# Will this change to a Trainium2 kernel pass its check?

The kernel runs 3 model parts in a row (dino, conformer, roberta) on the 8 cores of one Trainium2 chip. It is written with Tile and Bass and kept as a source tree under src/, which a build step joins into one file. The check builds it, runs it in the instruction-level simulator with the race detector on, and compares the outputs with a reference. The source before the change passes.

## The change

~~~diff
--- a/src/roberta/layers.py
+++ b/src/roberta/layers.py
@@ -6,11 +6,11 @@
 from src.roberta.plan import PAIRS
 from src.roberta.start import start
 from src.roberta.steps import (
-    A, ACT, add, B, down, down_both, exp_table, f_add, f_read, f_residual, f_root, f_scale, f_turn, own_z, POOL, read,
+    A, ACT, add, B, down, down_both, exp_table, f_add, f_read, f_residual, f_root, f_scale, f_turn, first_residual, own_z, POOL, read,
     residual, root, scale, send_down, Steps, turn, w,
 )
 def begin_B(layer):
-    return (own_z(B, 1), own_z(B, 0)) if layer == 0 else (own_z(B, 1),)
+    return (first_residual(B), own_z(B, 1), own_z(B, 0)) if layer == 0 else (own_z(B, 1),)
 def _ffn(k, steps, layer):
     ffn, scratch = steps.ffn, k.consts.scratch
     if layer == 0:
--- a/src/roberta/orders.py
+++ b/src/roberta/orders.py
@@ -11,12 +11,11 @@
     S(A, 1), top(A, 1), S(A, 0), own("w_v", 2), own("w_v", 3), own_out("w_v", on=ACT), peer("w_v", 0),
     peer("w_v", 1), turn_top(A, 1), top(A, 0), turn_top(A, 0), copy_top(A, 0), S(B, 0), top(B, 0), ST(A, 0),
     exps(A, 0), copy_top(A, 1, on=ACT), peer("w_v", 2), peer("w_v", 3), peer_out("w_v", on=ACT), ST(A, 1),
-    exps(A, 1), S(B, 1), PV(A, 0), first_residual(A), first_residual(B),
-    mix(A, 0), turn_top(B, 0), copy_top(B, 0), PV(A, 1), turn_mix(A, 0), copy_mix(A, 0, on=ACT),
+    exps(A, 1), S(B, 1), PV(A, 0), mix(A, 0), turn_top(B, 0), copy_top(B, 0), PV(A, 1), turn_mix(A, 0), copy_mix(A, 0, on=ACT),
     ST(B, 0), exps(B, 0), mix(A, 1), turn_mix(A, 1), copy_mix(A, 1), O(A, 0, 0), O(A, 0, 1),
     send_O(A, 0, on=ACT), O(A, 2, 0), O(A, 2, 1), send_O(A, 2, on=ACT), top(B, 1), turn_top(B, 1),
-    O(A, 3, 0), copy_top(B, 1), own_z(A, 0), own_z(A, 2), ST(B, 1), exps(B, 1), PV(B, 0), O(A, 3, 1), mix(B, 0), send_O(A, 3, on=ACT),
-    own_z(A, 3), turn_mix(B, 0), copy_mix(B, 0, on=ACT), PV(B, 1), mix(B, 1), add(A, 0), w(28), norm_columns, turn_mix(B, 1),
+    O(A, 3, 0), copy_top(B, 1), first_residual(A), own_z(A, 0), own_z(A, 2), ST(B, 1), exps(B, 1), PV(B, 0),
+    O(A, 3, 1), mix(B, 0), send_O(A, 3, on=ACT), own_z(A, 3), turn_mix(B, 0), copy_mix(B, 0, on=ACT), PV(B, 1), mix(B, 1), add(A, 0), w(28), norm_columns, turn_mix(B, 1),
     copy_mix(B, 1, on=ACT), O(B, 1, 0), O(B, 1, 1), send_O(B, 1, on=ACT), add(A, 2), add(A, 3), root(A, on=ACT),
     O(B, 0, 0), O(B, 0, 1), send_O(B, 0, on=ACT), gelu_table, scale(A, 0), warm(2), turn(A, 0), scale(A, 1), turn(A, 1),
     read(A, 4, on=ACT), turn(A, 2), read(A, 0), read(A, 6), read(A, 1), read(A, 7), read(A, 2), read(A, 3),
@@ -38,9 +37,8 @@
         Q_out(B, 1, on=ACT), PV(A, 1), mix(A, 1), turn_mix(A, 0), copy_mix(A, 0, on=ACT), ST(B, 0), exps(B, 0),
         S(B, 1), turn_mix(A, 1), copy_mix(A, 1), O(A, 0, 0), O(A, 0, 1), send_O(A, 0, on=ACT),
         O(A, 2, 0), O(A, 2, 1), send_O(A, 2, on=ACT), top(B, 1), turn_top(B, 1), O(A, 3, 0),
-        copy_top(B, 1), own_z(A, 0), own_z(A, 2), ST(B, 1), exps(B, 1), PV(B, 0), O(A, 3, 1), mix(B, 0), send_O(A, 3, on=ACT), own_z(A, 3), add(A, 0),
-        turn_mix(B, 0), copy_mix(B, 0, on=ACT),
-        warm(1), PV(B, 1), mix(B, 1), warm(1), turn_mix(B, 1), copy_mix(B, 1, on=ACT), add(A, 2),
+        copy_top(B, 1), own_z(A, 0), own_z(A, 2), ST(B, 1), exps(B, 1), PV(B, 0), O(A, 3, 1), mix(B, 0),
+        send_O(A, 3, on=ACT), own_z(A, 3), add(A, 0), turn_mix(B, 0), copy_mix(B, 0, on=ACT), warm(1), PV(B, 1), mix(B, 1), warm(1), turn_mix(B, 1), copy_mix(B, 1, on=ACT), add(A, 2),
         add(A, 3), root(A, on=ACT), scale(A, 0), scale(A, 1), O(B, 1, 0), O(B, 1, 1), send_O(B, 1, on=ACT), gelu_table,
         O(B, 0, 0), O(B, 0, 1), turn(A, 0), turn(A, 1), turn(A, 2), read(A, 0), send_OR(B, 0), w(behind_B), read(A, 1),
         read(A, 6), read(A, 2), read(A, 7), read(A, 4, on=ACT), read(A, 5, on=ACT), read(A, 3), up1(A),
~~~

## Review

The change moves first_residual(A) and first_residual(B) later in layer 0; B's moves into begin_B of layers.py. Where is first_residual defined, and which lines of src/ name it or begin_B?

~~~text
$ grep -rnE 'first_residual|begin_B|own_z' src
src/roberta/layers.py:9:    A, ACT, add, B, down, down_both, exp_table, f_add, f_read, f_residual, f_root, f_scale, f_turn, own_z, POOL, read,
src/roberta/layers.py:12:def begin_B(layer):
src/roberta/layers.py:13:    return (own_z(B, 1), own_z(B, 0)) if layer == 0 else (own_z(B, 1),)
src/roberta/layers.py:23:    steps(residual(A), *begin_B(layer), add(B, 0), add(B, 1), root(B, on=on), scale(B, 0), scale(B, 1))
src/roberta/layers.py:44:    steps(residual(A), *begin_B(NL - 1), add(B, 0), add(B, 1), root(B, on=POOL), scale(B, 0), scale(B, 1))
src/roberta/start.py:79:def first_residual(k, X):
src/roberta/steps.py:6:from src.roberta.start import first_residual as make_first_residual
src/roberta/steps.py:33:first_residual = step(lambda s, X, on: make_first_residual(s.k, X))
src/roberta/steps.py:44:own_z, _ = both_norms(lambda norm, ch, on: norm.begin(ch))
src/roberta/orders.py:3:    f_turn, first_residual, gelu, gelu_table, K, K_out, mix, norm_columns, O, own, own_out, peer, peer_out, POOL,
src/roberta/orders.py:4:    own_z, PV, Q, Q_out, read, root, S, scale, send_down, send_O, send_OR, ST, top, turn, turn_mix, turn_top, up1, up2,
src/roberta/orders.py:14:    exps(A, 1), S(B, 1), PV(A, 0), first_residual(A), first_residual(B),
src/roberta/orders.py:18:    O(A, 3, 0), copy_top(B, 1), own_z(A, 0), own_z(A, 2), ST(B, 1), exps(B, 1), PV(B, 0), O(A, 3, 1), mix(B, 0), send_O(A, 3, on=ACT),
src/roberta/orders.py:19:    own_z(A, 3), turn_mix(B, 0), copy_mix(B, 0, on=ACT), PV(B, 1), mix(B, 1), add(A, 0), w(28), norm_columns, turn_mix(B, 1),
src/roberta/orders.py:41:        copy_top(B, 1), own_z(A, 0), own_z(A, 2), ST(B, 1), exps(B, 1), PV(B, 0), O(A, 3, 1), mix(B, 0), send_O(A, 3, on=ACT), own_z(A, 3), add(A, 0),
~~~

first_residual is defined at src/roberta/start.py line 79 and, as a step, at src/roberta/steps.py line 33, and begin_B has two callers, lines 23 and 44 of layers.py. What does first_residual read, write and release, and which memory does start.py give it?

~~~text
$ cat -n src/roberta/start.py | sed -n '1,80p'
1	from src.common.base import ALU, BF16, P
2	from src.common.constants import spread_diagonal
3	from src.common.order import follow
4	from src.common.vectors import Columns
5	from src.roberta.config import D, DH, DL, KD, KF, NL, VP
6	from src.roberta.plan import keep_tiles
7	class Params:
8	    def __init__(self, k):
9	        self.k, self.rows = k, {}
10	    def _load(self, engine, ring, names, n, width, *layout):
11	        rows = self.k.ring_tile(ring)[0 : n * len(names), 0:width]
12	        columns = Columns(self.k.area("columns"), names[0], [(name, n) for name in names], *layout, rows=rows)
13	        columns.load(engine, self.k.ins)
14	        return columns
15	    def load_qk(self, engine):
16	        self.qk = self._load(engine, "zn", ("b_q", "b_k", "b_v"), NL, DL, DL // P)
17	    def load_ln(self, engine):
18	        self.ln = self._load(engine, "zn", ("g_a", "b_a", "g_m", "b_m"), NL, D, KD)
19	    def load_up(self, engine):
20	        self.up = self._load(engine, "z", ("b_up",), NL * KF, P)
21	    def make(self, *columns):
22	        k = self.k
23	        for c in columns:
24	            ps = k.bank(c.bank_shape(), BF16)
25	            c.turn(k.pe, ps)
26	            c.store(k.nc, ps)
27	            k.banks.release(ps)
28	    def bias(self, name, layer, c, n=1):
29	        at = self.qk.at[name][0] + layer
30	        return self.qk.cols[:, c, at : at + 1] if n == 1 else self.qk.cols[:, c : c + n, at]
31	    def norm_vectors(self, site, layer, kk):
32	        return [self.ln.col(name, layer, tile=kk) for name in (("g_a", "b_a"), ("g_m", "b_m"))[site]]
33	    def _raw(self, p, a, src, accum_op=ALU.bypass):
34	        flat = self.k.raw[:].rearrange("p a d -> p (a d)")
35	        dst = flat[p : p + 1, D * a : D * (a + src.shape[0])]
36	        self.k.nc.gpsimd.dma_start(out=dst, in_=src.flatten().unsqueeze(0), accum_op=accum_op)
37	    def load_raw_rows(self):
38	        ins = self.k.ins
39	        for p, name in ((0, "b_a"), (32, "b_m"), (64, "g_a"), (96, "g_m")):
40	            self._raw(p, 0, ins[name][:, :])
41	        self._raw(0, 0, ins["b_down"][:, :], ALU.add)
42	        self._raw(32, 0, ins["b_o"][1:NL, :], ALU.add)
43	    def broadcast_rows(self, site, layer, behind=None):
44	        k = self.k
45	        for what, p in (("g", (64, 96)[site]), ("s", (0, 32)[site])):
46	            area = k.area("sums" if (site, layer) == (1, NL - 1) else "rows")
47	            t = area.tile([P, D], BF16, name=f"row_{what}{site}{layer}")
48	            last = k.nc.gpsimd.partition_broadcast(t[:], k.raw[p : p + 1, layer, :])
49	            self.rows.setdefault((site, layer), []).append(t)
50	            if behind is not None:
51	                follow(k.tc, last, behind, "leave the SBUF port to DVE")
52	def prepare(k):
53	    k.raw = k.area("slab_1").place([P, 4, D], BF16, "raw")
54	    params = k.params = Params(k)
55	    params.load_qk(k.nc.scalar)
56	    params._raw(0, 3, k.ins["b_o"][0:1, :])
57	    params.load_ln(k.nc.gpsimd)
58	    params.load_raw_rows()
59	    k.bo_row = k.ring_tile("z")
60	    k.nc.gpsimd.partition_broadcast(k.bo_row[:], k.raw[0:1, 3, :])
61	    params.load_up(k.nc.gpsimd)
62	def start(k, before):
63	    nc = k.nc
64	    keep_tiles(k, before.image)
65	    k.exchange.sent("sent", before.flush())
66	    for t in k.v_tiles:
67	        nc.vector.memset(t[:, :, :, DH:VP], 1.0)
68	    for t in k.negm_tiles:
69	        nc.vector.memset(t[:], 0.0)
70	def selector(k):
71	    k.sel = k.area("small").tile([P, 4, P], BF16, name="sel")
72	    for par in range(2):
73	        spread_diagonal(k.nc, k.sel, k.consts.ident, slice(64 * par, 64 * (par + 1)), 4)
74	def bias_columns(k):
75	    selector(k)
76	    k.params.make(k.params.qk)
77	def norm_columns(k):
78	    k.params.make(k.params.ln, k.params.up)
79	def first_residual(k, X):
80	    res = k.res[0, X] = k.area("hidden").tile([P, D], BF16, name="res", bufs=3)
~~~

The old place, orders.py line 14, precedes every own_z of layer 0; the new place of B is layers.py line 13, after all of FIRST. Start.py was cut at line 80. What engine writes res, and from which operands?

~~~text
$ cat -n src/roberta/start.py | sed -n '79,120p'
79	def first_residual(k, X):
80	    res = k.res[0, X] = k.area("hidden").tile([P, D], BF16, name="res", bufs=3)
81	    k.nc.vector.tensor_tensor(out=res[:], in0=k.x_in[:, X, :], in1=k.bo_row[:], op=ALU.add)
~~~

The operands are k.x_in and k.bo_row, and bo_row is a tile of the z ring. The keep_tiles function that start.py line 64 calls comes from src/roberta/plan.py. Where does that file place hidden, the rings and the other areas?

~~~text
$ cat -n src/roberta/plan.py | sed -n '1,80p'
1	from itertools import cycle
2	from src.common.arena import Span
3	from src.common.base import BF16, CORES, P
4	from src.common.exchange import Block
5	from src.common.stream import Weight
6	from src.roberta.config import D, H, KD, KF, NL, T, VP
7	STAGES = ("layer_0", "layer_1", "layer_2")
8	AREAS = {
9	    "roberta.rings": Span(2048, 8192, "mlp_2", "layer_2"),
10	    "roberta.small": Span(10240, 11136, "layer_0", "layer_2"),
11	    "roberta.columns": Span(21376, 1152, "mlp_2", "layer_2"),
12	    "roberta.rows": Span(38912, 20480, "layer_0", "layer_2"),
13	    "roberta.sums": Span(75776, 16384, "layer_0", "layer_2"),
14	    "roberta.values": Span(100352, 4608, "layer_0", "layer_2"),
15	    "roberta.features": Span(162304, 13664, "layer_0", "layer_2"),
16	    "roberta.hidden": Span(192352, 20480, "layer_0", "layer_2"),
17	    "roberta.slab_0": Span(92160, 8192, "conv", "layer_2"),
18	    "roberta.slab_1": Span(175968, 8192, "mlp_2", "layer_2"),
19	    "roberta.slab_2": Span(104960, 49152, "mlp_2", "layer_2"),
20	    "roberta.slab_8": Span(59392, 16384, "mlp_2", "layer_2"),
21	    "roberta.slab_10": Span(184160, 8192, "mlp_2", "layer_2"),
22	    "roberta.slab_11": Span(154112, 8192, "mlp_2", "layer_2"),
23	    "roberta.slab_12": Span(22528, 16384, "layer_0", "layer_2"),
24	}
25	SLAB = 8192
26	RUN = 512
27	SLABS = tuple(name for name in AREAS if "slab" in name)
28	ARRIVALS = tuple((site, half, ch) for site in range(2) for half in range(2) for ch in range(2))
29	ARRIVALS += ((0, 0, 3), (1, 1, 3))
30	DONES = tuple((half, ch) for half in range(2) for ch in (0, 1, 3))
31	PAIRS = CORES // 2
32	GATHERS = ("rows0", *(f"rows1{pair}" for pair in range(PAIRS)))
33	BLOCK = Block(
34	    *("sums%d%d%d" % key for key in ARRIVALS), *("sent%d%d" % key for key in DONES),
35	    *GATHERS, "rows", "sent",
36	)
37	def keep_tiles(k, image):
38	    sums, small = k.area("sums"), k.area("small")
39	    k.recv = [sums.tile([P, D], BF16, name=f"recv{i}") for i in range(4)]
40	    for X in range(2):
41	        k.u[0, X] = k.u[1, X] = sums.tile([P, D], BF16, name=f"u{X}")
42	    k.x_T, k.y_T = (k.area("features").tile([P, KD, T], BF16, name=n) for n in ("x_T", "y_T"))
43	    k.v_tiles = [k.area("values").tile([P, 2, H, VP], BF16, name=f"v{i}") for i in range(2)]
44	    k.negm_tiles = [small.tile([P, 64], BF16, name=f"negm{i}") for i in range(4)]
45	    k.exchange.open(BLOCK, [*k.recv, k.rows_out.image, image])
46	def weights(k):
47	    rooms = cycle([room for room in k.arena.rooms(SLAB, *SLABS)])
48	    next(rooms), next(rooms)
49	    out = []
50	    def add(name, pieces):
51	        out.append(Weight(f"roberta.{name}", next(rooms), [P, 2, RUN], pieces))
52	    for layer in range(NL):
53	        piece = lambda name, i, c: k.ins[name][layer, 2 * P * i : 2 * P * (i + 1), RUN * c : RUN * (c + 1)]
54	        block = lambda name, i, c: piece(name, i, c).rearrange("(j p) n -> p j n", p=P)
55	        for name in ("w_k", "w_q", "w_v"):
56	            add(f"{name}{layer}", [block(name, i, 0) for i in range(4)])
57	        add(f"w_o{layer}", [block("w_o", i, c) for i in range(2) for c in range(2)])
58	        for s in range(4):
59	            add(f"w_up{layer}_{s}", [block("w_up", s, c) for c in range(4)])
60	        for s in range(4):
61	            add(f"w_down{layer}_{s}", [block("w_down", i, c) for i, c in down_pieces(layer, s)])
62	    return out
63	def down_pieces(layer, s):
64	    if layer == NL - 1:
65	        return [(4 * (s % 2) + j, s // 2) for j in range(4)]
66	    return [(2 * s + j, c) for j in range(2) for c in range(2)]
67	class Wide:
68	    def __init__(self, halves):
69	        self.halves = halves
70	    def __getitem__(self, at):
71	        rows, cols = at
72	        c = cols.start // RUN
73	        return self.halves[c][rows, cols.start - RUN * c : cols.stop - RUN * c]
74	def wide(weight, kk):
75	    first = kk // 2 * 2
76	    return Wide([t[:, kk % 2, :] for t in weight.tiles[first : first + 2]])
77	def qkv(k, layer, name, kk, lo, hi):
78	    return k.weight(f"{name}{layer}").at(kk)[:, lo:hi]
79	def o(k, layer, kk):
80	    return wide(k.weight(f"w_o{layer}"), kk)
~~~

The hidden area spans 192352 to 212832 in AREAS. Which lines of src/roberta allocate or use areas, res, u or hidden, so that each hazard can be traced to its memory?

~~~text
$ grep -rnE 'area\(|k\.res|k\.u\[|\.place\(|image' src/roberta
src/roberta/layers.py:74:    nc, z, (gain, shift), small = k.nc, norm.z, k.params.rows[1, NL - 1], k.area("small")
src/roberta/layers.py:75:    out = k.fin[X] = k.area("hidden").tile([P, D], BF16, name="res", bufs=3)
src/roberta/layers.py:114:    out.arrived("rows0", out.image[:, :].rearrange("(t h p) d -> t h p d", t=PAIRS, h=2)[:, 0, :, :])
src/roberta/layers.py:118:        out.arrived(f"rows1{text}", view(out.image))
src/roberta/norm.py:20:        self.stats = Stats(k.nc, k.area("small"), 3)
src/roberta/norm.py:27:        mine, res = self.k.u[self.site, self.X][:, cols], self.k.res[self.site, self.X][:, cols]
src/roberta/norm.py:32:        mine = z if ch in self.begun else self.k.u[self.site, self.X][:, col(ch)]
src/roberta/norm.py:36:        k, small = self.k, self.k.area("small")
src/roberta/norm.py:60:        res = k.area("hidden").tile([P, D], BF16, name="res", bufs=3)
src/roberta/norm.py:63:        k.res[1 - self.site, self.X] = res
src/roberta/config.py:31:        return self.area("rings").tile([P, D], BF16, name=name, bufs=2)
src/roberta/start.py:12:        columns = Columns(self.k.area("columns"), names[0], [(name, n) for name in names], *layout, rows=rows)
src/roberta/start.py:46:            area = k.area("sums" if (site, layer) == (1, NL - 1) else "rows")
src/roberta/start.py:53:    k.raw = k.area("slab_1").place([P, 4, D], BF16, "raw")
src/roberta/start.py:64:    keep_tiles(k, before.image)
src/roberta/start.py:71:    k.sel = k.area("small").tile([P, 4, P], BF16, name="sel")
src/roberta/start.py:80:    res = k.res[0, X] = k.area("hidden").tile([P, D], BF16, name="res", bufs=3)
src/roberta/hand_over.py:44:        room = k.area("slab_0")
src/roberta/hand_over.py:45:        self.k, k.x_in = k, room.place([P, 2, D], BF16, "x_in")
src/roberta/hand_over.py:46:        own, peer = (room.place([P, KD, P], BF16, f"turned_{n}", (4 + 2 * i) * 1024) for i, n in enumerate(("own", "peer")))
src/roberta/plan.py:37:def keep_tiles(k, image):
src/roberta/plan.py:38:    sums, small = k.area("sums"), k.area("small")
src/roberta/plan.py:41:        k.u[0, X] = k.u[1, X] = sums.tile([P, D], BF16, name=f"u{X}")
src/roberta/plan.py:42:    k.x_T, k.y_T = (k.area("features").tile([P, KD, T], BF16, name=n) for n in ("x_T", "y_T"))
src/roberta/plan.py:43:    k.v_tiles = [k.area("values").tile([P, 2, H, VP], BF16, name=f"v{i}") for i in range(2)]
src/roberta/plan.py:45:    k.exchange.open(BLOCK, [*k.recv, k.rows_out.image, image])
src/roberta/attention.py:11:        self.qT, self.kT = (k.area("features").tile([P, 4, T], BF16, name=n) for n in ("qT", "kT"))
src/roberta/attention.py:61:        t = self.mT[X, g] = self.k.area("small").tile([P, P], BF16, name="mT", bufs=2)
src/roberta/attention.py:78:        p = self.pT[X, g] = k.area("small").tile([P, 2, 2, 2, P], BF16, name="pT", bufs=2)
src/roberta/attention.py:92:        mix = self.mix[X, g] = k.area("small").tile([P, 256], BF16, name="mix", bufs=2)
src/roberta/attention.py:93:        rec = k.area("small").tile([P, 4], F32, name="rec", bufs=2)
src/roberta/attention.py:100:            self.mixT[X] = k.area("small").tile([P, KO, P], BF16, name="mixT", bufs=2)
src/roberta/attention.py:121:            out=k.u[0, X][:, cols], in0=k.res[0, X][:, cols], scalar=0.5, in1=ps[:], op0=ALU.mult, op1=ALU.add
src/roberta/attention.py:124:        send_sums(k, 0, X, ch, k.u[0, X])
src/roberta/attention.py:127:        k.evacuate(k.u[0, X][:, self.o[X].cols(ch)], self.ps["o", X, ch], on_act)
src/roberta/attention.py:128:        send_sums(k, 0, X, ch, k.u[0, X])
src/roberta/ffn.py:15:            self.hT = self.k.area("hidden").tile([P, KF, T], BF16, name="hT")
src/roberta/ffn.py:72:        k, u, ps = self.k, self.k.u[1, X], self.ps[X, ch]
src/roberta/ffn.py:74:            out=u[:, col(ch)], in0=k.res[1, X][:, col(ch)], scalar=0.5, in1=ps[:], op0=ALU.mult, op1=ALU.add
~~~

The z ring has two slots by config.py line 31; x_in is placed in slab_0. Norm in src/roberta/norm.py takes a res at line 27. At which step is its z ring tile taken, and what do begin, add and residual read and write?

~~~text
$ cat -n src/roberta/norm.py | sed -n '1,75p'
1	from src.common.base import ALU, BF16, P
2	from src.common.norm import Stats, column, rstd_by_exp, rstd_by_newton, rstd_by_pow
3	from src.common.turn import Turn
4	from src.roberta.config import D, EPS, KEYS, col, half
5	def send_sums(k, site, X, ch, u, last=False):
6	    key = KEYS[ch]
7	    rows = lambda side: slice(64 * (1 - side), 64 * (2 - side)) if last else slice(0, P)
8	    dst = k.recv[2 * site + X]
9	    copy = (lambda side: dst[rows(side), col(ch)], lambda side: u[rows(side), col(ch)])
10	    k.exchange.to_pair(f"sums{site}{X}{key}", copy, sent=f"sent{X}{key}", sources=[u[:, col(ch)]], aside=last)
11	def receive_sums(k, site, X, ch):
12	    dst = k.recv[2 * site + X]
13	    k.exchange.wait(f"sums{site}{X}{KEYS[ch]}", [dst[:, col(ch)]])
14	    return dst[:, col(ch)]
15	class Norm:
16	    PARTS = (range(0, 4), range(4, 6), range(6, 8))
17	    def __init__(self, k, site, layer, X):
18	        self.k, self.site, self.layer, self.X = k, site, layer, X
19	        self.z = k.ring_tile("z")
20	        self.stats = Stats(k.nc, k.area("small"), 3)
21	        dst = k.x_T if site else k.y_T
22	        vectors = lambda kk: k.params.norm_vectors(site, layer, kk)
23	        self.turns = Turn(k, lambda: k.ring_tile("zn"), vectors, lambda kk: dst[:, kk, half(X)])
24	        self.banks, self.begun = {}, set()
25	    def begin(self, ch):
26	        z, cols = self.z[:, col(ch)], col(ch)
27	        mine, res = self.k.u[self.site, self.X][:, cols], self.k.res[self.site, self.X][:, cols]
28	        self.k.nc.vector.tensor_tensor(out=z, in0=mine, in1=res, op=ALU.add)
29	        self.begun.add(ch)
30	    def add(self, ch):
31	        z = self.z[:, col(ch)]
32	        mine = z if ch in self.begun else self.k.u[self.site, self.X][:, col(ch)]
33	        self.k.nc.vector.tensor_tensor(out=z, in0=mine, in1=receive_sums(self.k, self.site, self.X, ch), op=ALU.add)
34	        self.stats.count(z)
35	    def aggregate(self, on):
36	        k, small = self.k, self.k.area("small")
37	        self.moments()
38	        if on == "GpSimd":
39	            self.rstd = rstd_by_pow(k.nc, small, self.var, EPS, k.consts.minus_half)
40	        elif on == "ACT":
41	            self.rstd = column(small, "rstd")[:]
42	            rstd_by_exp(k.nc, self.rstd, self.var, k.consts.eps[EPS])
43	        else:
44	            self.rstd = rstd_by_newton(k.nc, small, self.var, EPS)
45	    def moments(self):
46	        self.mean, self.var = self.stats.moments(bufs=2)
47	    def normalize(self, ch):
48	        self.normalized = self.turns.normalize(col(ch), self.z[:, col(ch)], (self.mean, self.rstd))
49	    def transpose(self, part):
50	        kks = self.PARTS[part]
51	        self.banks[kks[-1]] = ps = self.k.bank([P, len(kks), P], BF16)
52	        self.turns.turn(kks, ps)
53	    def evacuate(self, kk, on_act):
54	        self.turns.read(kk, on_act)
55	        if kk in self.banks:
56	            self.k.banks.release(self.banks.pop(kk))
57	    def residual(self, on_pool):
58	        k, eng = self.k, self.k.nc.gpsimd if on_pool else self.k.nc.vector
59	        gain, shift = k.params.rows[self.site, self.layer]
60	        res = k.area("hidden").tile([P, D], BF16, name="res", bufs=3)
61	        eng.tensor_tensor(out=res[:], in0=self.turns.xh[:], in1=gain[:], op=ALU.mult)
62	        eng.tensor_tensor(out=res[:], in0=res[:], in1=shift[:], op=ALU.add)
63	        k.res[1 - self.site, self.X] = res
~~~

Norm takes its z ring tile at norm.py line 19, and Norm A's first write is by nc.vector at line 28. For x_in, how many pieces do the burst, run and w calls of src/ issue before layers.py line 23, counted against the slab_0 weight?

~~~text
$ grep -rnE 'burst\(|stream\.(run|add)|\.load\(|[^a-z_]w\(|weights\(|\.rooms\(|def up\b|def up_pipeline|attention\(' src
src/dino/params.py:31:    k.vectors.load(k.nc.gpsimd, k.ins)
src/dino/guard.py:91:def exact_attention(k):
src/dino/plan.py:117:def output_weights(k):
src/dino/plan.py:136:def weights(k):
src/dino/plan.py:137:    rooms = k.arena.rooms(W_SLOT, "dino.early", "dino.late_w", "dino.down_w", "dino.last_w")
src/dino/plan.py:143:        *output_weights(k),
src/dino/attention.py:62:def attention(k):
src/dino/attention.py:65:    exact_attention(k)
src/dino/ln1.py:29:    k.load("w_q")
src/dino/ln1.py:31:    k.load("w_k", behind=behind)
src/dino/ln1.py:132:    step(2, lambda: k.load("w_v", behind=chunks[2].normalized))
src/dino/ln1.py:192:    k.load("own_x", "ls_a", "w_o_a", "w_o_b", behind=behind, depth=2)
src/dino/ln1.py:193:    k.load("w_gate0", "w_up0", "w_gate1", depth=lambda i: 3 if i < 8 else 4)
src/dino/gate_up.py:52:            k.load("w_down3")
src/dino/oproj.py:67:    k.load("w_up1", behind=k.got_all, depth=3)
src/dino/oproj.py:68:    k.load("w_gate2", depth=1)
src/dino/oproj.py:80:    k.load("w_up2", "w_gate3", "w_up3", behind=k.ln2_done, depth=lambda i: (3, 4, 4)[i // PIECES])
src/dino/oproj.py:83:    k.load("w_down0", "w_down1", "w_down2", depth=4)
src/schedule.py:37:        m.stream.add([*dino_plan.weights(d), *conformer_plan.weights(c), *roberta_plan.weights(r)])
src/schedule.py:44:    dino_attention(d)
src/schedule.py:56:            c.load("w_f1down", "w_k", depth=2)
src/schedule.py:67:            conformer_attention(c)
src/schedule.py:80:    c.load("w_f1up")
src/schedule.py:83:    m.stream.burst(FIRST_BURST)
src/common/stream.py:39:    def burst(self, pieces, behind=None):
src/common/machine.py:40:        return self.stream.run(*(f"{self.name}.{n}" for n in names), **policy)
src/roberta/layers.py:21:        steps(w(8))
src/roberta/layers.py:31:    steps(w(12))
src/roberta/layers.py:104:            steps(*attention(18, 10))
src/roberta/start.py:13:        columns.load(engine, self.k.ins)
src/roberta/plan.py:46:def weights(k):
src/roberta/plan.py:47:    rooms = cycle([room for room in k.arena.rooms(SLAB, *SLABS)])
src/roberta/plan.py:81:def up(k, layer, kk, c):
src/roberta/steps.py:51:w = lambda n: lambda s: s.k.stream.burst(n, s.k.pe.last)
src/roberta/ffn.py:40:    def up(self, X, chunks):
src/roberta/ffn.py:47:    def up_pipeline(self, X, chunks, nb=3):
src/roberta/orders.py:9:    own_out("w_q", on=ACT), w(10), exp_table, peer("w_k", 2), peer("w_k", 3), peer_out("w_k"), peer("w_q", 2),
src/roberta/orders.py:19:    own_z(A, 3), turn_mix(B, 0), copy_mix(B, 0, on=ACT), PV(B, 1), mix(B, 1), add(A, 0), w(28), norm_columns, turn_mix(B, 1),
src/roberta/orders.py:27:def attention(first, behind_B):
src/roberta/orders.py:29:        send_down(B, 3), V(A, 0), Q(A, 2), w(first), Q(A, 0), K(A, 2), V(A, 1), K(A, 0), V(A, 2), Q(A, 1),
(54 lines in all)
~~~

The weights take their rooms from k.arena.rooms, plan.py line 47, and the arena is in src/common/arena.py. In which order does rooms give out the slabs, and which pool does the arena open?

~~~text
$ cat -n src/common/arena.py | sed -n '77,115p'
77	class Arena:
78	    def __init__(self, tc, stack, spans, banks, stages):
79	        self.stages = {s: i for i, s in enumerate(stages)}
80	        check_plan(spans, banks, self.stages)
81	        self.plan, self.bank_plan, self.areas, self.now = spans, banks, {}, stages[0]
82	        self.sbuf = stack.enter_context(tc.sbuf_pool(name="arena", bufs=1))
83	        self.psum = stack.enter_context(tc.psum_pool(name="banks", bufs=1))
84	    def enter(self, stage):
85	        assert self.stages[stage] == self.stages[self.now] + 1 or stage == self.now, f"{stage} after {self.now}"
86	        self.now = stage
87	    def check_stage(self, area):
88	        if not self.stages[area.first] <= self.stages[self.now] <= self.stages[area.last]:
89	            raise ValueError(f"area {area.name} is not in use in stage {self.now}")
90	    def area(self, name):
91	        if name not in self.areas:
92	            self.areas[name] = Area(self, name)
93	        return self.areas[name]
94	    def rooms(self, size, *names):
95	        for name in names:
96	            for i in range(self.plan[name].size // size):
97	                yield self.area(name).room(size, i * size)
98	    def bank(self, name, shape, dtype=F32, place=None):
99	        first, width, places = self.bank_plan[self.now][place or name]
100	        how = {} if places == 1 else {"tag": f"banks_{place or name}_{first}", "bufs": places}
101	        return bank_tile(self.psum, shape, dtype, name, first, width, **how)
102	    def free_banks(self, first=0):
103	        return FreeBanks(self.psum, first)
~~~

Rooms go in the order of SLABS; plan.py line 48 skips two, and SLABS holds fourteen rooms of 8192 bytes. Which lines of docs/ or the Tile guide say what happens when an old tile is used after its bytes were given to a newer tile?

~~~text
$ grep -rnE 'offset=N|older tile|old tile|overwritten|still in use|newer tile|same bytes|overlapp?ing tile|waits for .*tile|evict|no longer (own|hold)|later tile' docs
(library or docs, not printed)
~~~

The section "Tile offsets" of 02-tile.md, from line 46 on, treats overlapping tiles. What becomes of a read of the older tile emitted after the newer one?

~~~text
$ cat -n docs/trainium-docs/programming-models/02-tile.md | sed -n '22,72p'
(library or docs, not printed)
~~~

Line 48 of the guide says of tiles placed with offset= that Tile holds back the first write to such a tile until no use is left of any tile that was written there before. The schedule.py file holds the burst of first_of_roberta at line 83 and the stream's weight list at line 37. How large is FIRST_BURST, and which order have prepare and layers?

~~~text
$ cat -n src/schedule.py | sed -n '28,105p'
28	AREAS = {**CONSTANTS, **dino_plan.AREAS, **conformer_plan.AREAS, **roberta_plan.AREAS}
29	BANKS = {**dino_plan.BANKS, **conformer_plan.BANKS}
30	FIRST_BURST = 18
31	def run(tc, ins, outs):
32	    with contextlib.ExitStack() as stack:
33	        m = Machine(tc, stack, AREAS, BANKS, STAGES)
34	        d, c, r = (kind(m, ins[kind.name], out) for kind, out in zip((Dino, Conformer, Roberta), outs))
35	        for layer in (d, c, r):
36	            layer.rows_out = RowsOut(m, layer.name, layer.out)
37	        m.stream.add([*dino_plan.weights(d), *conformer_plan.weights(c), *roberta_plan.weights(r)])
38	        all_stages(m, d, c, r)
39	def all_stages(m, d, c, r):
40	    tc, enter = m.tc, m.arena.enter
41	    enter("ln1")
42	    ln1(d)
43	    enter("attention")
44	    dino_attention(d)
45	    tc.no_sync_barrier()
46	    with tc.manual_schedule(engines={ENG.PE, ENG.SP, ENG.Pool}):
47	        with tc.manual_schedule(engines={ENG.Activation, ENG.DVE}):
48	            enter("oproj")
49	            d.onward = Input(c)
50	            oproj_and_ln2(d)
51	            enter("gate_up")
52	            gate_up(d, lambda: first_of_conformer(m, c))
53	        tc.no_sync_barrier()
54	        with tc.manual_schedule():
55	            enter("down")
56	            c.load("w_f1down", "w_k", depth=2)
57	            c.table(INVERSE_ROOT)
58	            rest = down(d)
59	            enter("hand_over")
60	            own = own_slot(c, d.onward)
61	            for _ in rest:
62	                next(own)
63	            enter("mlp_1")
64	            close(d)
65	            mlp_1(c, d.rows_out)
66	            enter("attend")
67	            conformer_attention(c)
68	            enter("conv")
69	            c.onward = HandOver(r)
70	            convolution(c)
71	            enter("mlp_2")
72	            mlp_2(c, lambda: first_of_roberta(m, r))
73	            enter("layer_0")
74	            layers(r, (d.rows_out, c.rows_out))
75	            store(r)
76	            m.exchange.close()
77	def first_of_conformer(m, c):
78	    prepare_conformer(c)
79	    m.stream.depth = 3
80	    c.load("w_f1up")
81	def first_of_roberta(m, r):
82	    prepare_roberta(r)
83	    m.stream.burst(FIRST_BURST)
84	    m.stream.depth = 8
~~~

FIRST_BURST is 18, so 18 + 10 + 28 = 56 pieces may be issued by orders.py line 19. Schedule.py line 54 puts the layers under manual_schedule. Which lines of the Tile guide say how traced order and such a wait combine?

~~~text
$ grep -rnE 'manual_schedule|Deadlock detected|last use' docs/trainium-docs/programming-models/02-tile.md
(library or docs, not printed)
~~~

By line 184 of the guide, each engine that a manual_schedule region lists, or every engine without engines=, issues its instructions in the written order inside the region. By line 206, the compile stops there with "Deadlock detected!" when the slot that one instruction wants is freed by nothing but an instruction written behind it on its own engine. Does the check stop with a cycle of waits on the bytes of bo_row?

## Verdict

1. The change emits first_residual(A) before own_z(A, 0) in FIRST, and first_residual(B) in begin_B (layers.py lines 13 and 23), after all of FIRST. It reads k.bo_row and k.x_in[:, 1] on nc.vector (start.py line 81).
2. bo_row: config.py line 31 gives the z ring two slots. bo_row (start.py line 59) takes the first, load_up's rows (lines 61 and 20) the second, and Norm A's z (norm.py line 19) the slot of bo_row again. Before the change, both reads stood ahead of own_z(A, 0). Now own_z(A, 0), on nc.vector (norm.py line 28), writes z while B's read of bo_row comes later on the same engine.
3. For tiles placed with offset=, Tile makes the first write wait for the last use of every tile that was written there before, and schedule.py line 54 fixes the written order on every engine inside its region. The write waits for a read behind it: a cycle. This risk weighs most.
4. x_in: fourteen rooms, two skipped, twelve weights of four pieces in layer 0, so piece 49 starts w_k1 in slab_0. The bursts 18 + 10 + 28 = 56 reach it at w(28), orders.py line 19, before B's read. The load of w_k1 likely waits for that read too.
5. hidden: res keeps three buffers; B's tile now follows residual(A)'s. Sharing with hT was not traced; open, but light.
6. The build likely stops with the deadlock message.

Forecast: deadlock.

## The check

~~~text
tile_stack_dino_conformer_roberta.py: 50 modules, 3618 lines
E   concourse.bass_interp.DeadlockException: Deadlock detected!
E   Tile z_16451 (needed by I-16453, InstTensorTensor from src/roberta/norm.py:28) is waiting for a slot of tag 'roberta.rings.z' of pool 'arena' (bufs=2); all of that tag's slots are held by z_13483, z_13485.
E   If the tiles on a line above must be live at the same time, raise bufs= for their tag or give some of them another tag.
E   If tiles on the same bytes must be live at the same time, give one of them other bytes, for example with offset= or a larger ring window.
Core 0 deadlocked waiting for tile slot z_16451 (space=SB, bytes=262144, tag=Some("roberta.rings.z_arena_95")) in I-16453
(cores stuck: [0]; every core's waits and its program are in check.log)
1 failed
~~~

## Finding the cause

The run answered that the build stops: norm.py line 28 waits for a slot of roberta.rings.z, held by z_13483 and z_13485, as the second step of the trace described. This patch puts first_residual(B) directly behind first_residual(A) and ahead of own_z(A, 0). Does the kernel pass with both additions at that later place?

The message names z_16451, written at src/roberta/norm.py line 28, waiting for one of the two slots of roberta.rings.z, both held. The tiles of that tag are taken in the order bo_row (start.py line 59), the rows of load_up (line 20) and then Norm A's z, so the third needs the slot of bo_row or that of the rows of load_up, and norm_columns (orders.py line 18) reads those rows only behind own_z(A, 0). The change moved first_residual(B), which reads bo_row at start.py line 81, into begin_B (layers.py line 13), behind all of FIRST. The write of own_z(A, 0) stands ahead of that read on nc.vector, and manual_schedule keeps this order, so neither can go first. The same move also put the read of x_in behind w(28), whose pieces reach slab_0 (18 + 10 + 28 = 56 against 48 of layer 0).

~~~diff
--- a/src/roberta/layers.py
+++ b/src/roberta/layers.py
@@ -6,11 +6,11 @@
 from src.roberta.plan import PAIRS
 from src.roberta.start import start
 from src.roberta.steps import (
-    A, ACT, add, B, down, down_both, exp_table, f_add, f_read, f_residual, f_root, f_scale, f_turn, first_residual, own_z, POOL, read,
+    A, ACT, add, B, down, down_both, exp_table, f_add, f_read, f_residual, f_root, f_scale, f_turn, own_z, POOL, read,
     residual, root, scale, send_down, Steps, turn, w,
 )
 def begin_B(layer):
-    return (first_residual(B), own_z(B, 1), own_z(B, 0)) if layer == 0 else (own_z(B, 1),)
+    return (own_z(B, 1), own_z(B, 0)) if layer == 0 else (own_z(B, 1),)
 def _ffn(k, steps, layer):
     ffn, scratch = steps.ffn, k.consts.scratch
     if layer == 0:
--- a/src/roberta/orders.py
+++ b/src/roberta/orders.py
@@ -14,7 +14,7 @@
     exps(A, 1), S(B, 1), PV(A, 0), mix(A, 0), turn_top(B, 0), copy_top(B, 0), PV(A, 1), turn_mix(A, 0), copy_mix(A, 0, on=ACT),
     ST(B, 0), exps(B, 0), mix(A, 1), turn_mix(A, 1), copy_mix(A, 1), O(A, 0, 0), O(A, 0, 1),
     send_O(A, 0, on=ACT), O(A, 2, 0), O(A, 2, 1), send_O(A, 2, on=ACT), top(B, 1), turn_top(B, 1),
-    O(A, 3, 0), copy_top(B, 1), first_residual(A), own_z(A, 0), own_z(A, 2), ST(B, 1), exps(B, 1), PV(B, 0),
+    O(A, 3, 0), copy_top(B, 1), first_residual(A), first_residual(B), own_z(A, 0), own_z(A, 2), ST(B, 1), exps(B, 1), PV(B, 0),
     O(A, 3, 1), mix(B, 0), send_O(A, 3, on=ACT), own_z(A, 3), turn_mix(B, 0), copy_mix(B, 0, on=ACT), PV(B, 1), mix(B, 1), add(A, 0), w(28), norm_columns, turn_mix(B, 1),
     copy_mix(B, 1, on=ACT), O(B, 1, 0), O(B, 1, 1), send_O(B, 1, on=ACT), add(A, 2), add(A, 3), root(A, on=ACT),
     O(B, 0, 0), O(B, 0, 1), send_O(B, 0, on=ACT), gelu_table, scale(A, 0), warm(2), turn(A, 0), scale(A, 1), turn(A, 1),
~~~

The kernel likely builds and passes. Both reads of bo_row then stand ahead of the first write of Norm A's z on nc.vector, both reads of x_in stand ahead of w(28), and the res tiles are taken in the order A, B, residual(A) as before the change.

~~~text
tile_stack_dino_conformer_roberta.py: 50 modules, 3618 lines
Relative error of output 0 in the simulator: 3.045e-03
Relative error of output 1 in the simulator: 4.780e-03
Relative error of output 2 in the simulator: 7.146e-03
1 passed
~~~

The fix was run again with one part left out at a time (lines of the changed kernel):
- src/roberta/layers.py:9: not needed, the check passes without it.
- src/roberta/layers.py:13: needed; without it: E   concourse.bass_interp.DeadlockException: Deadlock detected!
- src/roberta/orders.py:17: needed; without it: E   KeyError: (0, 1)

What is left of the fix, which passes:

~~~diff
--- a/src/roberta/layers.py
+++ b/src/roberta/layers.py
@@ -10,7 +10,7 @@
     residual, root, scale, send_down, Steps, turn, w,
 )
 def begin_B(layer):
-    return (first_residual(B), own_z(B, 1), own_z(B, 0)) if layer == 0 else (own_z(B, 1),)
+    return (own_z(B, 1), own_z(B, 0)) if layer == 0 else (own_z(B, 1),)
 def _ffn(k, steps, layer):
     ffn, scratch = steps.ffn, k.consts.scratch
     if layer == 0:
--- a/src/roberta/orders.py
+++ b/src/roberta/orders.py
@@ -14,7 +14,7 @@
     exps(A, 1), S(B, 1), PV(A, 0), mix(A, 0), turn_top(B, 0), copy_top(B, 0), PV(A, 1), turn_mix(A, 0), copy_mix(A, 0, on=ACT),
     ST(B, 0), exps(B, 0), mix(A, 1), turn_mix(A, 1), copy_mix(A, 1), O(A, 0, 0), O(A, 0, 1),
     send_O(A, 0, on=ACT), O(A, 2, 0), O(A, 2, 1), send_O(A, 2, on=ACT), top(B, 1), turn_top(B, 1),
-    O(A, 3, 0), copy_top(B, 1), first_residual(A), own_z(A, 0), own_z(A, 2), ST(B, 1), exps(B, 1), PV(B, 0),
+    O(A, 3, 0), copy_top(B, 1), first_residual(A), first_residual(B), own_z(A, 0), own_z(A, 2), ST(B, 1), exps(B, 1), PV(B, 0),
     O(A, 3, 1), mix(B, 0), send_O(A, 3, on=ACT), own_z(A, 3), turn_mix(B, 0), copy_mix(B, 0, on=ACT), PV(B, 1), mix(B, 1), add(A, 0), w(28), norm_columns, turn_mix(B, 1),
     copy_mix(B, 1, on=ACT), O(B, 1, 0), O(B, 1, 1), send_O(B, 1, on=ACT), add(A, 2), add(A, 3), root(A, on=ACT),
     O(B, 0, 0), O(B, 0, 1), send_O(B, 0, on=ACT), gelu_table, scale(A, 0), warm(2), turn(A, 0), scale(A, 1), turn(A, 1),
~~~

## Why

The build stopped with "Deadlock detected!": z_16451, needed at src/roberta/norm.py line 28, waited for one of the two slots of roberta.rings.z, both held. bo_row (start.py line 59) and the load_up rows (line 20) take tiles of that tag before Norm A's z. The change put first_residual(B), which reads bo_row on nc.vector (line 81), behind own_z(A, 0), which writes that z on nc.vector, under the manual_schedule of schedule.py line 54. With first_residual(B) ahead of own_z(A, 0), the kernel passed. That patch also put the read of x_in back ahead of w(28), so the runs do not isolate that read; the message names z alone. In these runs the build deadlocked with a read of bo_row written behind own_z(A, 0), and the check passed with both reads ahead of it.

Read before the verdict: src/roberta/start.py:1-80, src/roberta/start.py:79-120, src/roberta/plan.py:1-80, src/roberta/norm.py:1-75, src/common/arena.py:77-115, docs/trainium-docs/programming-models/02-tile.md:22-72, src/schedule.py:28-105.
